# Will this change to a Trainium2 kernel pass its check?

The kernel runs 4 model parts in a row (eva02, gmlpl, whispd, pythia410) on the 8 cores of one Trainium2 chip. It is written with Tile and Bass and kept as a source tree under src/, which a build step joins into one file. The check builds it, runs it in the instruction-level simulator with the race detector on, and compares the outputs with a reference. The source before the change passes.

## The change

~~~diff
--- a/src/common/warm.py
+++ b/src/common/warm.py
@@ -16,14 +16,16 @@
     s.keep(s.primed, k.prime, k.ones)
 class Fill:
     def __init__(self, env):
-        self.env, self.left, self.held = env, [], []
+        self.env, self.first, self.left, self.held = env, [], [], []
     def add(self, work, needs=False):
         self.left.append((work, needs))
+    def urge(self, work):
+        self.first.append((work, False))
     def put(self, s, n=1, banks=(BANK,), hold=False):
-        found = bool(self.left)
-        for i in range(min(n, len(self.left))):
+        found = bool(self.first or self.left)
+        for i in range(min(n, len(self.first) + len(self.left))):
             bank = banks[i % len(banks)]
-            work, needs = self.left.pop(0)
+            work, needs = (self.first or self.left).pop(0)
             self.settle(s, None if needs else bank)
             wait(self.env.nc.tensor, *(s.used.values() if needs else [s.used.get(bank)]))
             body = work(s, bank)
--- a/src/eva02/attention.py
+++ b/src/eva02/attention.py
@@ -6,12 +6,12 @@
 from src.eva02 import config as c
 HALF = c.TOKENS // 2
 class Pipeline:
-    def __init__(self, env, p, k, wave, warmers=0):
-        self.env, self.nc, self.p, self.k, self.w = env, env.nc, p, k, p.w[wave]
+    def __init__(self, env, p, k, warmers=0):
+        self.env, self.nc, self.p, self.k = env, env.nc, p, k
         self.warmers = warmers
-        self.units = [(slot, h) for slot in c.WAVES[wave] for h in range(c.HEADS)]
+        self.units = [(p.w[w], i, h) for w, slots in c.WAVES.items() for i in range(len(slots)) for h in range(c.HEADS)]
         self.n = len(self.units)
-        self.round, self.turn, self.pair_of = 0, 0, []
+        self.round, self.turn, self.pair_of, self.ahead = 0, 0, [], False
     def use(self, s):
         self.s = s
         self.scored, self.top, self.expd, self.normed, self.turned, self.copied, self.valued = ({} for _ in range(7))
@@ -23,16 +23,16 @@
     def give(self, pair, tick):
         self.freed[pair] = tick
     def scores(self, u):
-        slot, h = self.units[u]
+        w, slot, h = self.units[u]
         nc, p, rows = self.nc, self.p, slice(64 * h, 64 * h + 64)
         pair, free = self.take()
         self.pair_of.append(pair)
         ps = self.env.arena.pair(pair, HALF)
         wait(nc.tensor, free)
         for i in range(2):
-            mm = nc.tensor.matmul(ps[:, i, :], lhsT=self.w.q[rows, u // 2 * 128:(u // 2 + 1) * 128], rhs=p.kk[rows, i * HALF:(i + 1) * HALF], start=True, stop=True)
+            mm = nc.tensor.matmul(ps[:, i, :], lhsT=w.q[rows, slot * 128:(slot + 1) * 128], rhs=p.kk[rows, i * HALF:(i + 1) * HALF], start=True, stop=True)
         t = self.scored[u] = self.s.pe(mm)
-        self.s.keep(t, self.w.q, p.kk, self.env.arena.pairs[pair])
+        self.s.keep(t, w.q, p.kk, self.env.arena.pairs[pair])
     def maximum(self, u):
         nc, p, pair = self.nc, self.p, self.pair_of[u]
         wait(nc.vector, self.scored.get(u), self.expd.get(u - 2))
@@ -70,31 +70,44 @@
         self.copied[u] = t
         self.s.keep(t, p.pt[i], self.env.arena.pairs[2])
     def values(self, u):
-        slot, h = self.units[u]
-        nc, p, rows, w = self.nc, self.p, slice(64 * h, 64 * h + 64), self.w
+        w, slot, h = self.units[u]
+        nc, p, rows = self.nc, self.p, slice(64 * h, 64 * h + 64)
         mix = self.env.arena.bank(6, 128)
-        wait(nc.tensor, self.copied.get(u), self.mixed.get(u // 2 - 1))
+        wait(nc.tensor, self.copied.get(u), self.mixed.get(u // 2 - 1), self.s.used.get(6))
         for j in range(c.SLOTS):
             mm = nc.tensor.matmul(mix[rows, :], lhsT=p.v[:, j, rows], rhs=p.pt[u % 2][:, j * 128:(j + 1) * 128], start=j == 0, stop=j == c.SLOTS - 1)
         t = self.valued[u] = self.s.pe(mm)
         self.s.keep(t, p.v, p.pt[u % 2], self.env.arena.pairs[3])
         if h == 1:
-            i = u // 2
             wait(nc.scalar, t)
-            t = self.mixed[i] = self.s.act(nc.scalar.activation(out=w.mixt[:, i * 128:(i + 1) * 128], in_=mix, func=Act.Identity, bias=p.cols("b_v")))
+            t = self.mixed[u // 2] = self.s.act(nc.scalar.activation(out=w.mixt[:, slot * 128:(slot + 1) * 128], in_=mix, func=Act.Identity, bias=p.cols("b_v")))
             self.s.keep(t, w.mixt, p.cols.cols, self.env.arena.pairs[3])
+            for half in range(2):
+                self.env.fill.urge(lambda s, bank, half=half: self.out(s, bank, w, slot, half, u // 2))
+    def out(self, s, bank, w, slot, half, i):
+        nc, p, ps, cols = self.nc, self.p, self.env.arena.bank(bank), slice(half * 512, half * 512 + 512)
+        wait(nc.tensor, self.mixed.get(i) if s is self.s else None)
+        t = s.pe(nc.tensor.matmul(ps, lhsT=w.mixt[:, slot * 128:(slot + 1) * 128], rhs=p.wo[:, cols], start=True, stop=True))
+        yield
+        on_dve = bank % 2 == 0
+        wait(nc.vector if on_dve else nc.scalar, t)
+        u = s.dve(nc.vector.tensor_copy(w.part[:, slot, cols], ps)) if on_dve else s.act(nc.scalar.copy(w.part[:, slot, cols], ps))
+        s.keep(t, w.mixt, p.wo)
+        s.keep(u, w.part)
+        return u
     def run(self, rounds):
         for _ in range(rounds):
-            r, self.round = self.round, self.round + 1
+            r = self.round
             if r == 0:
                 self.scores(0)
                 self.maximum(0)
                 self.exponential(0)
                 self.scores(1)
                 warm(self.env, self.s, self.k, 8)
-            if r + 1 < self.n:
+            if r + 1 < self.n and not self.ahead:
                 self.maximum(r + 1)
                 self.exponential(r + 1)
+            self.round, self.ahead = r + 1, False
             if r + 2 < self.n:
                 self.scores(r + 2)
             self.env.fill.put(self.s) or warm(self.env, self.s, self.k, self.warmers)
@@ -104,23 +117,18 @@
             if 0 <= r - 1 < self.n:
                 self.copy(r - 1)
                 self.values(r - 1)
-    def out(self, i):
-        nc, p, w, s = self.nc, self.p, self.w, self.s
-        pair, free = self.take()
-        ps = self.env.arena.pair(pair)
-        wait(nc.tensor, self.mixed.get(i), free)
-        for h in range(2):
-            mm = nc.tensor.matmul(ps[:, h, :], lhsT=w.mixt[:, i * 128:(i + 1) * 128], rhs=p.wo[:, h * 512:(h + 1) * 512], start=True, stop=True)
-        t = s.pe(mm)
-        wait(nc.vector, t)
-        a = s.dve(nc.vector.tensor_copy(w.part[:, i, 0:512], ps[:, 0, :]))
-        wait(nc.scalar, t)
-        b = s.act(nc.scalar.copy(w.part[:, i, 512:1024], ps[:, 1, :]))
-        self.give(pair, [a, b])
-        s.keep(t, w.mixt, p.wo)
-        s.keep([a, b], w.part, self.env.arena.pairs[pair])
+    def turn_over(self):
+        r, self.round = self.round, self.round + 1
+        self.env.fill.put(self.s)
+        self.copy(r - 1)
+        self.values(r - 1)
+        self.maximum(r + 1)
+        self.scores(r + 2)
+        self.env.fill.put(self.s, 2, (7, 6))
+        self.exponential(r + 1)
+        self.normalize(r)
+        self.transpose(r)
     def finish(self):
         self.run(self.n + 1 - self.round)
-        for i in range(self.w.n):
-            self.out(i)
+        self.env.fill.put(self.s, len(self.env.fill.first), (7, 6, 1, 0))
 
--- a/src/eva02/own.py
+++ b/src/eva02/own.py
@@ -3,7 +3,6 @@
 from src.common.norm import row_apply, row_stats
 from src.common.own import add_rows, seed_rows, sum_rows
 from src.common.section import wait
-from src.common.warm import warm
 from src.eva02 import config as c
 def high(x):
     return x[:].bitcast(BF16)[:, 1::2]
@@ -11,15 +10,19 @@
     ps = env.arena.pair(pair, 512, w.own)
     ticks = sum_rows(env, s, k, ps, w.land, w.n, 16, [(k.ones[:, :w.own], p.brow[0]), (k.ident[:w.own, :w.own], w.xo)])
     s.keep(ticks[-1], w.land, w.xo, p.brow[0], k.picks[16][0], k.ident, k.ones)
-    warm(env, s, k, 6 if w.name == "a" else 0)
     return ticks
-def norm_attention(env, s, k, w, pair, ticks):
+def norm_attention(env, s, k, w, pair, ticks, pipe=None):
     nc = env.nc
     ps = env.arena.pair(pair, 512, w.own)
     t = row_stats(env, s, w.ln, [(ps[:, h, :], ticks[h]) for h in range(2)], c.EPS)
+    if pipe:
+        pipe.maximum(pipe.round + 1)
     for h in range(2):
         wait(nc.scalar, w.ln.read[h])
         copied = s.act(nc.scalar.copy(w.x1[:, h * 512:(h + 1) * 512], ps[:, h, :]))
+    if pipe:
+        pipe.exponential(pipe.round + 1)
+        pipe.ahead = True
     done = row_apply(env, s, w.ln, w.xn[:], w.x1[:], [t, copied])
     s.keep(copied, env.arena.pairs[pair])
     s.keep(done, w.xn, w.x1)
--- a/src/eva02/steps.py
+++ b/src/eva02/steps.py
@@ -54,16 +54,18 @@
     if n:
         with Section(env, "pieces") as s:
             env.fill.put(s, n, banks)
-def attend(env, pipe, rounds=None):
+def attend(env, pipe, rounds=None, turn_over=False):
     with Section(env, "eva_attend") as s:
         pipe.use(s)
         pipe.run(rounds) if rounds else pipe.finish()
-def own_rows(env, k, p, wave, pair, idle=0):
-    pair = pair if isinstance(pair, int) else pair.take()[0]
-    with Section(env, f"eva_own_{wave}") as s:
-        warm(env, s, k, idle)
-        ticks = own.sum_attention(env, s, p, k, p.w[wave], pair)
-        own.norm_attention(env, s, k, p.w[wave], pair, ticks)
+        if turn_over:
+            pipe.turn_over()
+def own_rows(env, k, p, pipe):
+    pair = pipe.take()[0]
+    with Section(env, "eva_own_a") as s:
+        ticks = own.sum_attention(env, s, p, k, p.w["a"], pair)
+        own.norm_attention(env, s, k, p.w["a"], pair, ticks, pipe.use(s))
+        env.fill.put(s, 3, (7, 4))
 def own_norm(env, k, p, wave, pair):
     with Section(env, f"eva_own_{wave}") as s:
         own.norm_attention(env, s, k, p.w[wave], pair, [None, None])
@@ -90,15 +92,17 @@
     if w.n - 1 in slots:
         t = shared_stats.turn_out(env, s, k, w.hst, w.st_rows, 6, st, ready)
         s.keep(t, pairs[3])
-def gate(env, k, p, wave, slots):
+def gate(env, k, p, wave, slots, pair_of):
     with Section(env, f"eva_gate_{wave}") as s:
-        gate_slots(env, s, k, p, p.w[wave], slots)
+        gate_slots(env, s, k, p, p.w[wave], slots, pair_of)
 def gate_and_seeds(env, k, p, pair):
     with Section(env, "eva_gate_b") as s:
+        env.fill.put(s, 1)
         gate_slots(env, s, k, p, p.w["b"], [0], extra=lambda: own.seed_ffn(env, s, p, k, p.w["a"], pair, True))
 def gate_last(env, last):
     with Section(env, "eva_gate_last") as s:
         last.start(s)
+        env.fill.put(s, len(env.fill.left))
 def finish_last(env, last):
     with Section(env, "eva_gate_out") as s:
         last.finish(s)
@@ -119,7 +123,8 @@
         if 0 in slots:
             ps_done, mv = shared_stats.collect(env, s, k, w.st_all, w.mv, w.n, 6, c.EPS)
             s.keep(ps_done, pairs[3])
-            warm(env, s, k, 8)
+            env.fill.put(s, 2)
+            warm(env, s, k, 2)
             ready = ffn.norm_hidden(env, s, p, k, w, mv, (4, 5, 6), ps_done)
             s.keep(s.now("act"), p.cols2.cols)
         used = {}
@@ -137,6 +142,7 @@
     with Section(env, f"eva_out_{wave}") as s:
         warm(env, s, k, idle)
         if wave == "a":
+            env.fill.put(s, 1)
             ps, ticks = own.sum_ffn(env, s, k, w, pair)
             done = own.copy_out(env, s, w, ps, norm.stats(s, ps, ticks, env.arena.pairs[pair]), pair)
             norm.apply(s, w.out, done)
--- a/src/gmlpl/steps.py
+++ b/src/gmlpl/steps.py
@@ -10,8 +10,8 @@
     with Section(env, "gmlp_ahead") as s:
         t = p.cols.turn(env, k.ident, s)
         s.keep(t, pairs[3], p.cols.cols)
-        done = spatial.turn_positions(env, s, p, k, (4, 5))
-        s.keep(done[-2:], pairs[2])
+        done = spatial.turn_positions(env, s, p, k, (2, 3))
+        s.keep(done[-2:], pairs[1])
 def project_in(env, k, p, wave, idle=0, main=True):
     w, pairs = p.w[wave], env.arena.pairs
     with Section(env, f"gmlp_in_{wave}") as s:
--- a/src/schedule.py
+++ b/src/schedule.py
@@ -34,7 +34,7 @@
 TO_DRAM = "R (b a) d -> S b (R a) d"
 def program(env, k, stream, e, g, w, q):
     ea, eb, ga, gb = e.w["a"], e.w["b"], g.w["a"], g.w["b"]
-    pa, pb = Pipeline(env, e, k, "a", 2), Pipeline(env, e, k, "b", 2)
+    pipe = Pipeline(env, e, k, 2)
     e.cols2.clear(env)
     w.cols.clear(env)
     eload.first(env, e, stream)
@@ -46,32 +46,31 @@
     eload.third(env, e, stream)
     gload.weights(env, g, stream)
     with meet(env, "a", ea.land[:]) as m:
-        eva.attend(env, pa)
+        eva.attend(env, pipe, 4, turn_over=True)
         m.scatter(ea.part[:], a=16)
     eva.columns(env, k, e.cols2, w.cols)
     k.select(env)
     with meet(env, "a", ea.rows[:]) as m:
-        eva.attend(env, pb, 3)
-        eva.own_rows(env, k, e, "a", pb)
+        eva.attend(env, pipe, 3)
+        eva.own_rows(env, k, e, pipe)
         m.gather(ea.xn[:], SPREAD, a=16)
     wload.attention_weights(env, w, stream, after=ea.x1)
     wload.output_weights(env, w, stream, "o")
     with meet(env, "b", eb.land[:]) as m:
         eva.low(env, e, "a")
-        eva.attend(env, pb)
+        eva.attend(env, pipe)
         m.scatter(eb.part[:], a=16)
     with meet(env, "a", ea.st_all[:]) as m:
         eva.gate_and_sums(env, k, e, 2)
         m.gather(ea.st_rows[:], STATS)
     wload.ffn_weights(env, w, stream, after=ea.ht)
     with meet(env, "b", eb.rows[:]) as m:
-        eva.pieces(env, len(env.fill.left))
         eva.own_norm(env, k, e, "b", 2)
         m.gather(eb.xn[:], SPREAD, a=16)
+    eva.pieces(env, 3, (7, 6, 0))
     with meet(env, "a", ea.land[:]) as m:
-        eva.down(env, k, e, "a", idle=4)
+        eva.down(env, k, e, "a")
         m.scatter(ea.part[:], a=16)
-    wload.output_weights(env, w, stream, "co", after=ea.hidt)
     eva.gate_and_seeds(env, k, e, 1)
     with meet(env, "a", ga.rows[:], env.y0[0:2]) as m:
         eva.finish(env, k, e, "a", 1, OwnNorm(env, ga))
@@ -79,7 +78,7 @@
         m.gather(ea.out[:], TO_DRAM, a=16)
     last = LastSlot(env, e, k, eb, 0)
     with meet(env, "b", eb.st_all[:]) as m:
-        eva.gate(env, k, e, "b", [1])
+        eva.gate(env, k, e, "b", [1], (0, 2))
         eva.gate_last(env, last)
         gmlp.ahead(env, k, g)
         eva.finish_last(env, last)
@@ -89,6 +88,7 @@
         m.gather(ga.st_rows[:], STATS)
     wenter.residual_rows(env, w)
     eva.store(env, ea)
+    wload.output_weights(env, w, stream, "co")
     pload.values(env, q, stream, 0)
     pload.down(env, q, stream, 0)
     gmlp.project_main(env, k, g, "a")
@@ -127,8 +127,8 @@
         whisp.join(env, k, w, enter)
         m.gather(w.xn2[:], whisp.TO_ALL)
         m.gather(gb.st_rows[:], STATS)
+    eva.columns(env, k, q.cols)
     pythia.turn_keys(env, k, q, pcache.CHUNKS[:3])
-    eva.columns(env, k, q.cols)
     pcache.clear(env, q)
     with meet(env, "a", w.land[:, 0, :], w.y[:]) as m:
         whisp.feed_forward(env, k, w)
--- a/src/whispd/steps.py
+++ b/src/whispd/steps.py
@@ -58,7 +58,7 @@
         seed(env, k, ps, c.OWN, p.brow[1], [(mine, p.hi), (mine, p.lo)])
         def beside():
             prime(env, s, k, Act.Gelu_apprx_tanh)
-            env.fill.put(s, 1)
+            env.fill.put(s, 2, (7, 6))
         t = cross_attention.join(env, s, p, beside)
         u = cross_attention.turn_mix(env, s, p, k, 4, t)
         ticks = back(env, s, ps, p.cmixt, p.wco, u)
~~~

## Review

The diff moves the load wload.output_weights for "co" from before eva.gate_and_seeds to after eva.store in src/schedule.py, and reroutes attention output work through Fill. Where are output_weights, the fill queue and the tile wco defined and used?

~~~text
$ grep -rnE 'output_weights|fill\.|wco|\.used|def wait|Fill\(|hidt|\.first\b' src
src/gmlpl/steps.py:46:        env.fill.put(s, 3, (7, 3, 2))
src/gmlpl/pieces.py:10:            env.fill.add(lambda s, bank, kt=kt: self.turn(s, bank, kt))
src/gmlpl/pieces.py:12:            env.fill.add(lambda s, bank, i=i: self.gate(s, bank, i), needs=i == 0)
src/gmlpl/pieces.py:14:            env.fill.add(lambda s, bank, m=m: self.main(s, bank, m))
src/gmlpl/pieces.py:68:            fill.add(lambda s, bank, m=m: self.mix(s, bank, m))
src/gmlpl/pieces.py:71:                fill.add(lambda s, bank, i=i, h=h: self.partial(s, bank, i, h), needs=i + h == 0)
src/schedule.py:40:    eload.first(env, e, stream)
src/schedule.py:58:    wload.output_weights(env, w, stream, "o")
src/schedule.py:68:        eva.pieces(env, len(env.fill.left))
src/schedule.py:74:    wload.output_weights(env, w, stream, "co", after=ea.hidt)
src/schedule.py:147:        eva.pieces(env, len(env.fill.left))
src/schedule.py:166:        stream, env.fill = Stream(env), Fill(env)
src/common/warm.py:7:    wait(env.nc.tensor, s.used.get(BANK))
src/common/warm.py:28:            wait(self.env.nc.tensor, *(s.used.values() if needs else [s.used.get(bank)]))
src/common/warm.py:41:                s.used[held[0]] = stop.value
src/common/section.py:19:def wait(engine, *ticks):
src/common/section.py:29:        self.lines, self.kept, self.used, self.primed = env.lines, {}, {}, None
src/common/section.py:38:            self.env.fill.settle(self)
src/common/columns.py:5:        self.first, n, self.widths = {}, 0, {}
src/common/columns.py:7:            self.first[name], self.widths[name] = n, width
src/common/columns.py:18:            k, at = ap.shape[0] // width, self.first[name]
src/common/columns.py:33:        return self.cols[:, self.first[name]:self.first[name] + n]
src/common/columns.py:35:        at = self.first[name] + j
src/whispd/source.py:8:            fill.add(lambda s, bank, kt=kt: self.turn(s, bank, kt))
src/whispd/source.py:11:                fill.add(lambda s, bank, g=g, h=h: self.keys(s, bank, g, h), needs=g + h == 0)
src/whispd/source.py:13:            fill.add(lambda s, bank, i=i: self.values(s, bank, i))
src/whispd/plan.py:35:        self.wco = t("w_wco", [128, c.KT, c.D])
src/whispd/steps.py:19:        env.fill.put(s, len(env.fill.left), (7, 5))
src/whispd/steps.py:55:        env.fill.put(s, 2, (7, 6))
src/whispd/steps.py:61:            env.fill.put(s, 1)
src/whispd/steps.py:64:        ticks = back(env, s, ps, p.cmixt, p.wco, u)
src/whispd/steps.py:65:        s.keep(ticks[-1], p.cmixt, p.wco, p.brow[1], p.hi, p.lo, k.own[c.OWN], k.ones)
src/whispd/steps.py:67:        env.fill.put(s, len(env.fill.left), (6, 7))
src/whispd/load.py:19:def output_weights(env, p, stream, name, after=None):
src/whispd/load.py:20:    tile = {"o": p.wo, "co": p.wco}[name]
src/whispd/cross_attention.py:18:    env.fill.put(s, 1, hold=True)
src/whispd/cross_attention.py:25:    env.fill.settle(s)
src/pythia410/steps.py:12:        env.fill.put(s, 2) or warm(env, s, k, 8)
src/pythia410/steps.py:15:        env.fill.put(s, 1) or warm(env, s, k, 2)
src/pythia410/attention.py:14:    env.fill.put(s, 1) or warm(env, s, k, 3)
(57 lines in all)
~~~

The grep placed wco at src/whispd/plan.py line 35, its load at src/whispd/load.py line 19, and fill users in three model folders among the lines shown; the list is cut at 40 of 57 lines. What is the whole order of sections and loads around the moved calls in src/schedule.py?

~~~text
$ cat -n src/schedule.py | sed -n '30,108p'
30	from src.whispd.plan import Plan as WhispPlan
31	from src.whispd.source import Source
32	ZONES = (("const", 1792), ("front", 43520), ("main", 22528), ("wave_a", 33920), ("wave_b", 44288), ("side", 58496), ("link", 8192))
33	ORDERED = {mybir.EngineType.PE, mybir.EngineType.Activation, mybir.EngineType.DVE, mybir.EngineType.Pool}
34	TO_DRAM = "R (b a) d -> S b (R a) d"
35	def program(env, k, stream, e, g, w, q):
36	    ea, eb, ga, gb = e.w["a"], e.w["b"], g.w["a"], g.w["b"]
37	    pa, pb = Pipeline(env, e, k, "a", 2), Pipeline(env, e, k, "b", 2)
38	    e.cols2.clear(env)
39	    w.cols.clear(env)
40	    eload.first(env, e, stream)
41	    wload.mask(env, w)
42	    eload.second(env, e, stream)
43	    wload.source(env, w, stream)
44	    eva.project(env, k, e)
45	    Source(env, w, k, env.fill)
46	    eload.third(env, e, stream)
47	    gload.weights(env, g, stream)
48	    with meet(env, "a", ea.land[:]) as m:
49	        eva.attend(env, pa)
50	        m.scatter(ea.part[:], a=16)
51	    eva.columns(env, k, e.cols2, w.cols)
52	    k.select(env)
53	    with meet(env, "a", ea.rows[:]) as m:
54	        eva.attend(env, pb, 3)
55	        eva.own_rows(env, k, e, "a", pb)
56	        m.gather(ea.xn[:], SPREAD, a=16)
57	    wload.attention_weights(env, w, stream, after=ea.x1)
58	    wload.output_weights(env, w, stream, "o")
59	    with meet(env, "b", eb.land[:]) as m:
60	        eva.low(env, e, "a")
61	        eva.attend(env, pb)
62	        m.scatter(eb.part[:], a=16)
63	    with meet(env, "a", ea.st_all[:]) as m:
64	        eva.gate_and_sums(env, k, e, 2)
65	        m.gather(ea.st_rows[:], STATS)
66	    wload.ffn_weights(env, w, stream, after=ea.ht)
67	    with meet(env, "b", eb.rows[:]) as m:
68	        eva.pieces(env, len(env.fill.left))
69	        eva.own_norm(env, k, e, "b", 2)
70	        m.gather(eb.xn[:], SPREAD, a=16)
71	    with meet(env, "a", ea.land[:]) as m:
72	        eva.down(env, k, e, "a", idle=4)
73	        m.scatter(ea.part[:], a=16)
74	    wload.output_weights(env, w, stream, "co", after=ea.hidt)
75	    eva.gate_and_seeds(env, k, e, 1)
76	    with meet(env, "a", ga.rows[:], env.y0[0:2]) as m:
77	        eva.finish(env, k, e, "a", 1, OwnNorm(env, ga))
78	        m.gather(ga.xn[:], SPREAD, a=16)
79	        m.gather(ea.out[:], TO_DRAM, a=16)
80	    last = LastSlot(env, e, k, eb, 0)
81	    with meet(env, "b", eb.st_all[:]) as m:
82	        eva.gate(env, k, e, "b", [1])
83	        eva.gate_last(env, last)
84	        gmlp.ahead(env, k, g)
85	        eva.finish_last(env, last)
86	        m.gather(eb.st_rows[:], STATS)
87	    with meet(env, "a", ga.st_all[:]) as m:
88	        gmlp.project_in(env, k, g, "a", main=False)
89	        m.gather(ga.st_rows[:], STATS)
90	    wenter.residual_rows(env, w)
91	    eva.store(env, ea)
92	    pload.values(env, q, stream, 0)
93	    pload.down(env, q, stream, 0)
94	    gmlp.project_main(env, k, g, "a")
95	    eva.collect_hidden(env, k, e, "b")
96	    EvaPieces(env, e, k, eb).down(env.fill)
97	    with meet(env, "a", w.land[:, 0, :], ga.land[:], w.xb[:], env.y1[0:2], eb.land[:], w.mg[:]) as m:
98	        gmlp.mix(env, k, g, lambda s: normalize(env, s, eb, None))
99	        m.scatter(g.part3[:], whisp.TO_OWNERS, a=wc.OWN)
100	        gmlp.partials(env, k, g)
101	        m.scatter(ga.part[:], a=16)
102	        whisp.enter_rows(env, k, w, g.bout, 1)
103	        m.gather(w.y1[:], whisp.TO_ALL)
104	        eva.pieces(env, 3, (7, 5))
105	        gmlp.finish(env, k, g, "a", ea.out, 1)
106	        m.gather(ga.out[:], TO_DRAM, a=16)
107	        pload.keys(env, q, stream, pcache.CHUNKS, after=w.xb)
108	        whisp.self_norm(env, k, w)
~~~

The first grep placed wco at src/whispd/plan.py line 35. Where is w_wco placed, and beside which tiles?

~~~text
$ cat -n src/whispd/plan.py | sed -n '1,75p'
1	from src.common.arena import F32
2	from src.common.columns import Columns
3	from src.common.norm import NormBuffers
4	from src.whispd import config as c
5	class Plan:
6	    def __init__(self, env, k):
7	        a, s = env.arena, env.src
8	        t = a["side"].take
9	        self.wckv = t("w_wckv", [128, c.KT, 2, c.COLS])
10	        self.wqkv = t("w_wqkv", [128, c.KT, 3, c.COLS])
11	        env.whisp_kept = a["side"].at
12	        self.wcq = t("w_wcq", [128, c.KT, c.COLS])
13	        self.wup = t("w_wup", [128, c.KT, c.FF])
14	        self.wdown = t("w_wdown", [128, c.FK, c.D])
15	        at = a["side"].at
16	        self.ckt = [t(f"w_ckt{g}", [n, c.SRC]) for g, (_, n) in enumerate(c.GROUPS)]
17	        self.cv = t("w_cv", [128, c.ST, c.COLS])
18	        env.whisp_source = at, a["side"].at
19	        self.bv = t("w_bv", [1, 2, c.COLS])
20	        self.brow = [t(f"w_brow{i}", [1, c.D]) for i in range(3)]
21	        self.mask = t("w_mask", [c.T, c.T])
22	        self.pay = t("w_pay", [c.T, c.PAY], F32)
23	        at = a["side"].at
24	        self.pd = t("w_pd", [c.T, c.D])
25	        self.y2own = t("w_y2own", [c.OWN, c.D])
26	        a["side"].rewind(at)
27	        self.hi = t("w_hi", [c.T, c.D])
28	        self.lo = t("w_lo", [c.T, c.D])
29	        at = env.whisp_outputs = a["side"].at
30	        self.mem = t("w_mem", [128, c.ST, c.D])
31	        self.memt = t("w_memt", [128, c.KT, c.SRC])
32	        end = a["side"].at
33	        a["side"].rewind(at)
34	        self.wo = t("w_wo", [128, c.KT, c.D])
35	        self.wco = t("w_wco", [128, c.KT, c.D])
36	        assert a["side"].at == end
37	        self.hid = t("w_hid", [128, c.FK, c.T])
38	        self.land = t("w_land", [c.T, 1, c.D])
39	        vec = [(n, s("whispd_" + n), 128) for n in ("g_a", "b_a", "g_c", "b_c", "g_m", "b_m", "b_up")]
40	        for n in ("b_q", "b_k", "b_cq", "b_ck"):
41	            vec += [(f"{n}{g}", env.ins["whispd_" + n][x:x + m], m) for g, (x, m) in enumerate(c.GROUPS)]
42	        self.cols = Columns(env, a["side"], "w", 6, vec)
43	        self.tokens(env, k)
44	    def tokens(self, env, k):
45	        zone = env.arena["main"]
46	        zone.rewind(env.main_free)
47	        t = zone.take
48	        at = zone.at
49	        self.mix = t("w_mix", [c.HALF, c.COLS])
50	        zone.rewind(at)
51	        self.pays = t("w_pays", [c.OWN, 8, c.PAY], F32)
52	        zone.rewind(at)
53	        self.x0 = t("w_x0", [c.OWN, c.D])
54	        self.y1 = t("w_y1", [c.OWN, c.D])
55	        self.xn2 = t("w_xn2", [c.OWN, c.D])
56	        at = zone.at
57	        self.y = t("w_y", [c.T, c.D])
58	        env.whisp_y = at, zone.at
59	        zone.rewind(at)
60	        self.xb = t("w_xb", [c.T, c.D])
61	        self.xn = t("w_xn", [c.T, c.D])
62	        self.ln = [NormBuffers(zone, f"w_ln{i}", n, c.D, k.power) for i, n in enumerate((c.T, c.T, c.OWN))]
63	        self.ht = t("w_ht", [128, c.KT, c.T])
64	        self.q = [t(f"w_q{g}", [n, c.T]) for g, (_, n) in enumerate(c.GROUPS)]
65	        self.kt = [t(f"w_kt{g}", [n, c.T]) for g, (_, n) in enumerate(c.GROUPS)]
66	        self.v = t("w_v", [c.T, c.COLS])
67	        self.neg = t("w_neg", [c.T, c.HEADS], F32)
68	        self.sum = t("w_sum", [c.T, c.HEADS], F32)
69	        self.p = t("w_p", [c.HALF, c.HEADS, c.T])
70	        self.pt = t("w_pt", [c.T, c.HEADS, c.HALF])
71	        self.mixt = t("w_mixt", [128, c.KT, c.T])
72	        self.cmixt = t("w_cmixt", [128, c.KT, c.OWN])
73	        self.oh = t("w_oh", [c.OWN, c.D])
74	        self.ol = t("w_ol", [c.OWN, c.D])
75	        self.fm = t("w_fm", [c.OWN, 4, 24], F32)
~~~

The first grep showed source pieces at src/whispd/source.py lines 8 to 13 enter the fill queue. What do turn, keys and values read, write and wait for?

~~~text
$ cat -n src/whispd/source.py | sed -n '1,60p'
1	from concourse.mybir import ActivationFunctionType as Act
2	from src.common.section import wait
3	from src.whispd import config as c
4	class Source:
5	    def __init__(self, env, p, k, fill):
6	        self.env, self.nc, self.p, self.k = env, env.nc, p, k
7	        for kt in range(c.KT):
8	            fill.add(lambda s, bank, kt=kt: self.turn(s, bank, kt))
9	        for g in range(len(c.GROUPS)):
10	            for h in range(2):
11	                fill.add(lambda s, bank, g=g, h=h: self.keys(s, bank, g, h), needs=g + h == 0)
12	        for i in range(c.ST):
13	            fill.add(lambda s, bank, i=i: self.values(s, bank, i))
14	    def turn(self, s, bank, kt):
15	        nc, p = self.nc, self.p
16	        ps = self.env.arena.bank16(bank, c.SRC)
17	        for i in range(c.ST):
18	            tr = nc.tensor.transpose(ps[:, i * 128:(i + 1) * 128], p.mem[:, i, kt * 128:(kt + 1) * 128], self.k.ident[:])
19	        t = s.pe(tr)
20	        yield
21	        wait(nc.scalar, t)
22	        u = s.act(nc.scalar.copy(p.memt[:, kt, :], ps))
23	        s.keep(t, p.mem, self.k.ident)
24	        s.keep(u, p.memt)
25	        return u
26	    def keys(self, s, bank, g, h):
27	        nc, p, (x, m) = self.nc, self.p, c.GROUPS[g]
28	        ps, cols = self.env.arena.bank(bank, 384, m), slice(h * 384, (h + 1) * 384)
29	        for kt in range(c.KT):
30	            mm = nc.tensor.matmul(ps, lhsT=p.wckv[:, kt, 0, x:x + m], rhs=p.memt[:, kt, cols], start=kt == 0, stop=kt == c.KT - 1)
31	        t = s.pe(mm)
32	        yield
33	        wait(nc.scalar, t)
34	        u = s.act(nc.scalar.activation(out=p.ckt[g][:, cols], in_=ps, func=Act.Identity, bias=p.cols(f"b_ck{g}")))
35	        s.keep(t, p.wckv, p.memt)
36	        s.keep(u, p.ckt[g], p.cols.cols)
37	        return u
38	    def values(self, s, bank, i):
39	        nc, p = self.nc, self.p
40	        ps = self.env.arena.bank(bank, c.COLS)
41	        nc.tensor.matmul(ps, lhsT=self.k.ones[:], rhs=p.bv[:, 1, :], start=True, stop=False)
42	        for kt in range(c.KT):
43	            mm = nc.tensor.matmul(ps, lhsT=p.memt[:, kt, i * 128:(i + 1) * 128], rhs=p.wckv[:, kt, 1, :], start=False, stop=kt == c.KT - 1)
44	        t = s.pe(mm)
45	        yield
46	        wait(nc.scalar, t)
47	        u = s.act(nc.scalar.copy(p.cv[:, i, :], ps))
48	        s.keep(t, p.memt, p.wckv, self.k.ones, p.bv)
49	        s.keep(u, p.cv)
50	        return u
~~~

The reads show wo and wco sharing bytes with mem and memt (plan lines 29 to 36), so six turns must precede the "o" load and all keys and values the "co" load. Open hazards: that count, PSUM banks 0 to 7 shared by pieces, the wait that out pieces lose, norm order. How does src/common/warm.py order and settle pieces?

~~~text
$ cat -n src/common/warm.py | sed -n '1,60p'
1	from src.common.section import wait
2	BANK = 7
3	def warm(env, s, k, n):
4	    if not n:
5	        return None
6	    from_ident = k.ident[:].unsqueeze(1).to_broadcast([128, 4, 128])
7	    wait(env.nc.tensor, s.used.get(BANK))
8	    for _ in range(n):
9	        mm = env.nc.tensor.matmul(env.arena.bank(BANK), lhsT=k.ident[:], rhs=from_ident, start=True, stop=True)
10	    t = s.pe(mm)
11	    s.keep(t, k.ident, *env.arena.homes([BANK]))
12	    return t
13	def prime(env, s, k, func):
14	    wait(env.nc.scalar, s.primed)
15	    s.primed = s.act(env.nc.scalar.activation(out=k.prime[:], in_=k.ones[:, :1], func=func))
16	    s.keep(s.primed, k.prime, k.ones)
17	class Fill:
18	    def __init__(self, env):
19	        self.env, self.left, self.held = env, [], []
20	    def add(self, work, needs=False):
21	        self.left.append((work, needs))
22	    def put(self, s, n=1, banks=(BANK,), hold=False):
23	        found = bool(self.left)
24	        for i in range(min(n, len(self.left))):
25	            bank = banks[i % len(banks)]
26	            work, needs = self.left.pop(0)
27	            self.settle(s, None if needs else bank)
28	            wait(self.env.nc.tensor, *(s.used.values() if needs else [s.used.get(bank)]))
29	            body = work(s, bank)
30	            next(body)
31	            self.held.append((bank, body))
32	            if not hold:
33	                self.settle(s, bank)
34	        return found
35	    def settle(self, s, bank=None):
36	        for held in [h for h in self.held if bank in (None, h[0])]:
37	            self.held.remove(held)
38	            try:
39	                next(held[1])
40	            except StopIteration as stop:
41	                s.used[held[0]] = stop.value
42	                s.keep(stop.value, *self.env.arena.homes([held[0]]))
~~~

The diff rewrites Pipeline. The open question is which banks scores, transposes and values use, and which waits guard each bank there.

~~~text
$ cat -n src/eva02/attention.py | sed -n '1,80p'
1	from concourse.mybir import AluOpType as Alu
2	from concourse.mybir import ActivationFunctionType as Act
3	from src.common.env import AX
4	from src.common.section import wait
5	from src.common.warm import warm
6	from src.eva02 import config as c
7	HALF = c.TOKENS // 2
8	class Pipeline:
9	    def __init__(self, env, p, k, wave, warmers=0):
10	        self.env, self.nc, self.p, self.k, self.w = env, env.nc, p, k, p.w[wave]
11	        self.warmers = warmers
12	        self.units = [(slot, h) for slot in c.WAVES[wave] for h in range(c.HEADS)]
13	        self.n = len(self.units)
14	        self.round, self.turn, self.pair_of = 0, 0, []
15	    def use(self, s):
16	        self.s = s
17	        self.scored, self.top, self.expd, self.normed, self.turned, self.copied, self.valued = ({} for _ in range(7))
18	        self.mixed, self.freed = {}, [None, None]
19	        return self
20	    def take(self):
21	        pair, self.turn = self.turn % 2, self.turn + 1
22	        return pair, self.freed[pair]
23	    def give(self, pair, tick):
24	        self.freed[pair] = tick
25	    def scores(self, u):
26	        slot, h = self.units[u]
27	        nc, p, rows = self.nc, self.p, slice(64 * h, 64 * h + 64)
28	        pair, free = self.take()
29	        self.pair_of.append(pair)
30	        ps = self.env.arena.pair(pair, HALF)
31	        wait(nc.tensor, free)
32	        for i in range(2):
33	            mm = nc.tensor.matmul(ps[:, i, :], lhsT=self.w.q[rows, u // 2 * 128:(u // 2 + 1) * 128], rhs=p.kk[rows, i * HALF:(i + 1) * HALF], start=True, stop=True)
34	        t = self.scored[u] = self.s.pe(mm)
35	        self.s.keep(t, self.w.q, p.kk, self.env.arena.pairs[pair])
36	    def maximum(self, u):
37	        nc, p, pair = self.nc, self.p, self.pair_of[u]
38	        wait(nc.vector, self.scored.get(u), self.expd.get(u - 2))
39	        t = self.top[u] = self.s.dve(nc.vector.tensor_reduce(out=p.neg[u % 2][:], in_=self.env.arena.pair(pair, HALF), axis=AX.XY, op=Alu.max, negate=True))
40	        self.s.keep(t, p.neg[u % 2], self.env.arena.pairs[pair])
41	    def exponential(self, u):
42	        nc, p, pair, i = self.nc, self.p, self.pair_of[u], u % 2
43	        wait(nc.scalar, self.top.get(u), self.turned.get(u - 2))
44	        t = self.expd[u] = self.s.act(nc.scalar.activation(out=p.p[i][:].rearrange("p (i n) -> p i n", i=2), in_=self.env.arena.pair(pair, HALF), func=Act.Exp, bias=p.neg[i][:], accum_out=p.sum[i][:]))
45	        self.give(pair, t)
46	        self.s.keep(t, p.neg[i], p.p[i], p.sum[i], self.env.arena.pairs[pair])
47	    def normalize(self, u):
48	        nc, p, i = self.nc, self.p, u % 2
49	        wait(nc.vector, self.expd.get(u))
50	        wait(nc.vector, self.s.dve(nc.vector.reciprocal(p.sum[i][:], p.sum[i][:])))
51	        t = self.normed[u] = self.s.dve(nc.vector.tensor_scalar(out=p.p[i][:], in0=p.p[i][:], scalar1=p.sum[i][:], scalar2=None, op0=Alu.mult))
52	        self.s.keep(t, p.p[i], p.sum[i])
53	    def transpose(self, u):
54	        nc, p = self.nc, self.p
55	        pt = self.env.arena.bank16(4 + u % 2, c.TOKENS)
56	        wait(nc.tensor, self.normed.get(u), self.copied.get(u - 2))
57	        for j in range(c.SLOTS):
58	            mm = nc.tensor.transpose(pt[:, j * 128:(j + 1) * 128], p.p[u % 2][:, j * 128:(j + 1) * 128], self.k.ident[:])
59	        t = self.turned[u] = self.s.pe(mm)
60	        self.s.keep(t, p.p[u % 2], self.k.ident, self.env.arena.pairs[2])
61	    def copy(self, u):
62	        nc, p, i = self.nc, self.p, u % 2
63	        pt = self.env.arena.bank16(4 + i, c.TOKENS)
64	        if u % 3 == 0 or self.env.fill.left:
65	            wait(nc.vector, self.turned.get(u), self.valued.get(u - 2))
66	            t = self.s.dve(nc.vector.tensor_copy(p.pt[i][:], pt))
67	        else:
68	            wait(nc.scalar, self.turned.get(u), self.valued.get(u - 2))
69	            t = self.s.act(nc.scalar.copy(p.pt[i][:], pt))
70	        self.copied[u] = t
71	        self.s.keep(t, p.pt[i], self.env.arena.pairs[2])
72	    def values(self, u):
73	        slot, h = self.units[u]
74	        nc, p, rows, w = self.nc, self.p, slice(64 * h, 64 * h + 64), self.w
75	        mix = self.env.arena.bank(6, 128)
76	        wait(nc.tensor, self.copied.get(u), self.mixed.get(u // 2 - 1))
77	        for j in range(c.SLOTS):
78	            mm = nc.tensor.matmul(mix[rows, :], lhsT=p.v[:, j, rows], rhs=p.pt[u % 2][:, j * 128:(j + 1) * 128], start=j == 0, stop=j == c.SLOTS - 1)
79	        t = self.valued[u] = self.s.pe(mm)
80	        self.s.keep(t, p.v, p.pt[u % 2], self.env.arena.pairs[3])
~~~

The diff alters gate, own_rows and down. The open question is which banks and pairs each section of src/eva02/steps.py uses beside the fill pieces.

~~~text
$ cat -n src/eva02/steps.py | sed -n '50,129p'
50	            wait(env.nc.tensor, free)
51	            free = cols.turn(env, k.ident, s)
52	            s.keep(free, cols.cols, env.arena.pairs[3])
53	def pieces(env, n, banks=(7, 6)):
54	    if n:
55	        with Section(env, "pieces") as s:
56	            env.fill.put(s, n, banks)
57	def attend(env, pipe, rounds=None):
58	    with Section(env, "eva_attend") as s:
59	        pipe.use(s)
60	        pipe.run(rounds) if rounds else pipe.finish()
61	def own_rows(env, k, p, wave, pair, idle=0):
62	    pair = pair if isinstance(pair, int) else pair.take()[0]
63	    with Section(env, f"eva_own_{wave}") as s:
64	        warm(env, s, k, idle)
65	        ticks = own.sum_attention(env, s, p, k, p.w[wave], pair)
66	        own.norm_attention(env, s, k, p.w[wave], pair, ticks)
67	def own_norm(env, k, p, wave, pair):
68	    with Section(env, f"eva_own_{wave}") as s:
69	        own.norm_attention(env, s, k, p.w[wave], pair, [None, None])
70	def low(env, p, wave):
71	    with Section(env, f"eva_low_{wave}") as s:
72	        own.low(env, s, p.w[wave])
73	def gate_slots(env, s, k, p, w, slots, pair_of=(0, 1, 0), extra=None, beside=None):
74	    pairs = env.arena.pairs
75	    g = ffn.Gate(env, s, p, k, w, {i: pair_of[i] for i in slots})
76	    ready = None
77	    if 0 in slots:
78	        ready = turn_slots(env, s, k, w.rows, w.ht, (4, 5, 6), p.cols2, "g_m", "b_m", (1, 3, 5), g.block, extra=extra)
79	        s.keep(ready[-3:], pairs[2], pairs[3])
80	        s.keep(ready, p.cols2.cols)
81	    else:
82	        for kt in range(c.KT):
83	            g.block(kt)
84	    prime(env, s, k, Act.Silu)
85	    env.rank_on(env.nc.vector)
86	    for i in slots:
87	        st = g.activate(i)
88	    if beside:
89	        beside()
90	    if w.n - 1 in slots:
91	        t = shared_stats.turn_out(env, s, k, w.hst, w.st_rows, 6, st, ready)
92	        s.keep(t, pairs[3])
93	def gate(env, k, p, wave, slots):
94	    with Section(env, f"eva_gate_{wave}") as s:
95	        gate_slots(env, s, k, p, p.w[wave], slots)
96	def gate_and_seeds(env, k, p, pair):
97	    with Section(env, "eva_gate_b") as s:
98	        gate_slots(env, s, k, p, p.w["b"], [0], extra=lambda: own.seed_ffn(env, s, p, k, p.w["a"], pair, True))
99	def gate_last(env, last):
100	    with Section(env, "eva_gate_last") as s:
101	        last.start(s)
102	def finish_last(env, last):
103	    with Section(env, "eva_gate_out") as s:
104	        last.finish(s)
105	def gate_and_sums(env, k, p, pair):
106	    w = p.w["b"]
107	    with Section(env, "eva_gate_a") as s:
108	        ticks = []
109	        def sums():
110	            ticks.extend(own.sum_attention(env, s, p, k, w, pair))
111	            s.keep(ticks, env.arena.pairs[pair])
112	        gate_slots(env, s, k, p, p.w["a"], range(2), beside=sums)
113	def down(env, k, p, wave, slots=None, idle=0):
114	    w, pairs = p.w[wave], env.arena.pairs
115	    slots = range(w.n) if slots is None else slots
116	    with Section(env, f"eva_down_{wave}") as s:
117	        warm(env, s, k, idle)
118	        ready = None
119	        if 0 in slots:
120	            ps_done, mv = shared_stats.collect(env, s, k, w.st_all, w.mv, w.n, 6, c.EPS)
121	            s.keep(ps_done, pairs[3])
122	            warm(env, s, k, 8)
123	            ready = ffn.norm_hidden(env, s, p, k, w, mv, (4, 5, 6), ps_done)
124	            s.keep(s.now("act"), p.cols2.cols)
125	        used = {}
126	        for i in slots:
127	            used[i] = ffn.down_slot(env, s, p, w, i, i % 2, ready, used.get(i - 2))
128	def collect_hidden(env, k, p, wave):
129	    w = p.w[wave]
~~~

Those lines showed that a piece waits on the used entry of its own bank, or on all of used if it was added with needs, and that scores, transposes and values use pairs 0 and 1, banks 4 and 5, bank 6. The new out writes w.part while scores still read q. Where do the EVA plan tiles part, q, mixt, land, x1 and rows lie in each zone?

~~~text
$ grep -rnE '^(WAVES|TOKENS|SLOTS|HEADS|KT|D|F|FF|COLS|GROUPS|ST|SRC|OWN) ?=|rewind|at = |\bself\.[a-z0-9_]+ = (t|take|z|zone\.take)\(|(WAVES|TOKENS|SLOTS|HEADS|KT).*=' src/eva02
src/eva02/config.py:2:SLOTS = len(ORDER)
src/eva02/config.py:3:TOKENS = 128 * SLOTS
src/eva02/config.py:4:D = 1024
src/eva02/config.py:5:KT = D // 128
src/eva02/config.py:6:HEADS = 2
src/eva02/config.py:8:COLS = HEADS * HD
src/eva02/config.py:9:FF = 336
src/eva02/config.py:12:WAVES = {"a": (0, 1), "b": (2, 3, 4)}
src/eva02/front.py:35:                dst = p.csx[:, i].rearrange("p s (h e two) -> p s h e two", h=c.HEADS, two=2)[:, :, :, :, two]
src/eva02/plan.py:11:        self.ht = t("e_ht", [128, c.KT, c.TOKENS])
src/eva02/plan.py:13:        self.cs = t("e_cs", [128, 2, c.SLOTS, 32])
src/eva02/plan.py:14:        self.csx = t("e_csx", [128, 2, c.SLOTS, 128])
src/eva02/plan.py:15:        self.ga16 = t("e_ga16", [128, 2, c.KT])
src/eva02/plan.py:16:        self.ga = t("e_ga", [128, 2, c.KT], F32)
src/eva02/plan.py:17:        self.raw = t("e_rawk", [128, c.TOKENS])
src/eva02/plan.py:20:        a["front"].rewind()
src/eva02/plan.py:21:        self.wgu = t("e_wgu", [128, c.KT, 2, c.FF])
src/eva02/plan.py:22:        self.wdown = t("e_wdown", [c.FFW, c.FFK, c.D])
src/eva02/plan.py:25:        self.bgu = t("e_bgu", [1, 2, c.FF])
src/eva02/plan.py:31:        self.cos = t("e_cos", [128, c.TOKENS])
src/eva02/plan.py:32:        self.sin = t("e_sin", [128, c.TOKENS])
src/eva02/plan.py:33:        self.rot = t("e_rot", [128, 128])
src/eva02/plan.py:35:        self.bq8 = t("e_bq8", [128, 1], F32)
src/eva02/plan.py:36:        self.kk = t("e_kk", [128, c.TOKENS])
src/eva02/plan.py:37:        self.v = t("e_v", [128, c.SLOTS, c.COLS])
src/eva02/plan.py:42:        self.wo = t("e_wo", [128, c.D])
src/eva02/plan.py:49:        self.land = t(f"e_land_{w}", [128, n, c.D])
src/eva02/plan.py:50:        self.rows = t(f"e_rows_{w}", [128, n, c.D])
src/eva02/plan.py:51:        self.ht = t(f"e_ht2_{w}", [128, c.KT, n * 128])
src/eva02/plan.py:52:        self.part = t(f"e_part_{w}", [128, n, c.D])
src/eva02/plan.py:53:        self.raw = t(f"e_raw_{w}", [128, n * 128])
src/eva02/plan.py:54:        self.q = t(f"e_q_{w}", [128, n * 128])
src/eva02/plan.py:55:        self.mixt = t(f"e_mixt_{w}", [128, n * 128])
src/eva02/plan.py:56:        self.xo = t(f"e_xo_{w}", [own, c.D])
src/eva02/plan.py:57:        self.x1 = t(f"e_x1_{w}", [own, c.D], F32)
src/eva02/plan.py:58:        self.xn = t(f"e_xn2_{w}", [own, c.D])
src/eva02/plan.py:60:        self.hid = t(f"e_hid_{w}", [128, n, c.FF])
src/eva02/plan.py:61:        self.hst = t(f"e_hst_{w}", [128, n, STATS], F32)
src/eva02/plan.py:62:        self.st_rows = t(f"e_str_{w}", [n * STATS, 128], F32)
src/eva02/plan.py:63:        self.st_all = t(f"e_sta_{w}", [n * STATS, 8, 128], F32)
(43 lines in all)
~~~

The grep gave waves of 2 and 3 slots with 2 heads, so 10 units, and takes in plan lines 11 to 63, with the rewind of the front zone at line 20. From those lines: do part, q and mixt share bytes with each other?

~~~text
$ cat -n src/eva02/plan.py | sed -n '6,72p'
6	    def __init__(self, env, k):
7	        a, s = env.arena, env.src
8	        t = a["front"].take
9	        self.x = [t(f"e_x{i}", [128, c.D]) for i in range(c.SLOTS)]
10	        self.xn = [t(f"e_xn{i}", [128, c.D]) for i in range(c.SLOTS)]
11	        self.ht = t("e_ht", [128, c.KT, c.TOKENS])
12	        self.wk, self.wq, self.wv = (t(f"e_w{n}", [128, c.KT, c.COLS]) for n in "kqv")
13	        self.cs = t("e_cs", [128, 2, c.SLOTS, 32])
14	        self.csx = t("e_csx", [128, 2, c.SLOTS, 128])
15	        self.ga16 = t("e_ga16", [128, 2, c.KT])
16	        self.ga = t("e_ga", [128, 2, c.KT], F32)
17	        self.raw = t("e_rawk", [128, c.TOKENS])
18	        self.ln1 = [NormBuffers(a["front"], f"e_ln1_{i}", 128, c.D, k.power) for i in range(c.SLOTS)]
19	        self.turnsin = [t("e_turnsin0", [128, c.TOKENS])]
20	        a["front"].rewind()
21	        self.wgu = t("e_wgu", [128, c.KT, 2, c.FF])
22	        self.wdown = t("e_wdown", [c.FFW, c.FFK, c.D])
23	        t = a["main"].take
24	        self.brow = [None, t("e_brow1", [1, c.D])]
25	        self.bgu = t("e_bgu", [1, 2, c.FF])
26	        self.silu = [t(f"e_silu{i}", [128, c.FF]) for i in range(2)]
27	        vec = [(n, s("eva02_" + n), 128) for n in ("g_m", "b_m")] + [(n, s("eva02_" + n), c.FFW) for n in ("g_hid", "b_hid")]
28	        self.cols2 = Columns(env, a["main"], "e2", 6, vec)
29	        env.main_free = a["main"].at
30	        self.brow[0] = t("e_brow0", [1, c.D])
31	        self.cos = t("e_cos", [128, c.TOKENS])
32	        self.sin = t("e_sin", [128, c.TOKENS])
33	        self.rot = t("e_rot", [128, 128])
34	        self.turnsin.append(t("e_turnsin1", [128, 384]))
35	        self.bq8 = t("e_bq8", [128, 1], F32)
36	        self.kk = t("e_kk", [128, c.TOKENS])
37	        self.v = t("e_v", [128, c.SLOTS, c.COLS])
38	        self.neg = [t(f"e_neg{i}", [128, 1], F32) for i in range(2)]
39	        self.sum = [t(f"e_sum{i}", [128, 1], F32) for i in range(2)]
40	        self.p = [t(f"e_p{i}", [128, c.TOKENS]) for i in range(2)]
41	        self.pt = [t(f"e_pt{i}", [128, c.TOKENS]) for i in range(2)]
42	        self.wo = t("e_wo", [128, c.D])
43	        self.w = {w: Wave(env, a["wave_" + w], k, w) for w in c.WAVES}
44	        self.cols = Columns(env, a["main"], "e", 6, [(n, s("eva02_" + n), 128) for n in ("b_q", "b_k", "b_v")])
45	class Wave:
46	    def __init__(self, env, zone, k, w):
47	        t, n, own = zone.take, len(c.WAVES[w]), c.own_rows(w)
48	        self.name, self.slots, self.own, self.n = w, c.WAVES[w], own, n
49	        self.land = t(f"e_land_{w}", [128, n, c.D])
50	        self.rows = t(f"e_rows_{w}", [128, n, c.D])
51	        self.ht = t(f"e_ht2_{w}", [128, c.KT, n * 128])
52	        self.part = t(f"e_part_{w}", [128, n, c.D])
53	        self.raw = t(f"e_raw_{w}", [128, n * 128])
54	        self.q = t(f"e_q_{w}", [128, n * 128])
55	        self.mixt = t(f"e_mixt_{w}", [128, n * 128])
56	        self.xo = t(f"e_xo_{w}", [own, c.D])
57	        self.x1 = t(f"e_x1_{w}", [own, c.D], F32)
58	        self.xn = t(f"e_xn2_{w}", [own, c.D])
59	        self.ln = NormBuffers(zone, f"e_ln2_{w}", own, c.D, k.power)
60	        self.hid = t(f"e_hid_{w}", [128, n, c.FF])
61	        self.hst = t(f"e_hst_{w}", [128, n, STATS], F32)
62	        self.st_rows = t(f"e_str_{w}", [n * STATS, 128], F32)
63	        self.st_all = t(f"e_sta_{w}", [n * STATS, 8, 128], F32)
64	        self.mv = t(f"e_mv_{w}", [128, n, 2], F32)
65	        self.hidt = t(f"e_hidt_{w}", [c.FFW, c.FFK, n * 128])
66	        self.out = env.arena["link"].take(f"e_out_{w}", [own, c.D])
~~~

Plan lines 49 to 55 take part, q and mixt one after another without rewind, so they share no bytes with each other. The last hunk puts two pieces with banks 7 and 6 inside cross_attention.join; the first grep showed a held piece at line 18 of that file. Which banks does join use around beside?

~~~text
$ cat -n src/whispd/cross_attention.py | sed -n '1,75p'
1	from concourse.mybir import AluOpType as Alu
2	from concourse.mybir import ActivationFunctionType as Act
3	from src.common.arena import BF16
4	from src.common.env import AX
5	from src.common.section import wait
6	from src.whispd import config as c
7	def attend(env, s, p, k, queries):
8	    nc, a = env.nc, env.arena
9	    stats = p.pay[:, c.COLS // 2:]
10	    out = a.bank(6, c.COLS, c.T).rearrange("p (h e) -> p h e", h=c.HEADS)
11	    scored, expd, turned, copied, valued = [], [], [], [], []
12	    wait(nc.tensor, queries)
13	    for h in range(c.HEADS):
14	        g, r = c.head_rows(h)
15	        for i in range(2):
16	            mm = nc.tensor.matmul(a.pair(h, 384, c.T)[:, i, :], lhsT=p.q[g][r:r + 64, :], rhs=p.ckt[g][r:r + 64, i * 384:(i + 1) * 384], start=True, stop=True)
17	        scored.append(s.pe(mm))
18	    env.fill.put(s, 1, hold=True)
19	    for h in range(c.HEADS):
20	        ps = a.pair(h, 384, c.T)
21	        wait(nc.vector, scored[h])
22	        top = s.dve(nc.vector.tensor_reduce(out=stats[:, h:h + 1], in_=ps, axis=AX.XY, op=Alu.max, negate=True))
23	        wait(nc.scalar, top)
24	        expd.append(s.act(nc.scalar.activation(out=p.cp[h][:].rearrange("p (i n) -> p i n", i=2), in_=ps, func=Act.Exp, bias=stats[:, h:h + 1], accum_out=stats[:, 3 + h:4 + h])))
25	    env.fill.settle(s)
26	    def turn(h):
27	        pt = a.bank16(2 * h, c.ST * c.T).rearrange("p (s t) -> p s t", s=c.ST)
28	        wait(nc.tensor, expd[h])
29	        for i in range(c.ST):
30	            tr = nc.tensor.transpose(pt[:, i, :], p.cp[h][:, i * 128:(i + 1) * 128], k.ident[:c.T, :c.T])
31	        turned.append(s.pe(tr))
32	        wait(nc.vector, turned[h], valued[h - 2] if h > 1 else None)
33	        copied.append(s.dve(nc.vector.tensor_copy(p.cpt[h % 2][:], pt)))
34	    def values(h):
35	        wait(nc.tensor, copied[h])
36	        for i in range(c.ST):
37	            mm = nc.tensor.matmul(out[:, h, :], lhsT=p.cpt[h % 2][:, i, :], rhs=p.cv[:, i, h * 64:(h + 1) * 64], start=i == 0, stop=i == c.ST - 1)
38	        valued.append(s.pe(mm))
39	    turn(0), turn(1), values(0), turn(2), values(1), values(2)
40	    wait(nc.vector, expd)
41	    r = s.dve(nc.vector.reciprocal(p.sum[:], stats[:, 3:6]))
42	    wait(nc.vector, r, valued[-1])
43	    done = s.dve(nc.vector.tensor_tensor(out=p.pay[:, :c.COLS // 2].bitcast(BF16).rearrange("p (h e) -> p h e", h=c.HEADS), in0=out, in1=p.sum[:].unsqueeze(2).to_broadcast([c.T, c.HEADS, 64]), op=Alu.mult))
44	    s.keep(valued[-1], *p.q, *p.ckt, p.cv, *p.cp, *p.cpt, k.ident)
45	    s.keep(done, p.pay, p.sum, *a.pairs[:4])
46	    return done
47	def join(env, s, p, beside):
48	    nc = env.nc
49	    stats = p.pays[:, :, c.COLS // 2:].rearrange("p (i j) s -> p i j s", i=2)
50	    neg, tot = stats[:, :, :, 0:3], stats[:, :, :, 3:6]
51	    view = lambda i, n: p.fm[:, i, :n * 12].rearrange("p (i j s) -> p i j s", i=n, j=4)
52	    low, w, den = view(0, 1), view(1, 2), view(2, 1)
53	    both = [c.OWN, 2, 4, 3]
54	    def dve(inst):
55	        t = s.dve(inst)
56	        wait(nc.vector, t)
57	        return t
58	    dve(nc.vector.tensor_tensor(out=low, in0=neg[:, 0:1], in1=neg[:, 1:2], op=Alu.min))
59	    t = dve(nc.vector.tensor_tensor(out=w, in0=low.to_broadcast(both), in1=neg, op=Alu.subtract))
60	    wait(nc.scalar, t)
61	    wait(nc.vector, s.act(nc.scalar.activation(out=p.fm[:, 1, :], in_=p.fm[:, 1, :], func=Act.Exp)))
62	    beside()
63	    dve(nc.vector.tensor_tensor(out=w, in0=w, in1=tot, op=Alu.mult))
64	    dve(nc.vector.tensor_tensor(out=den, in0=w[:, 0:1], in1=w[:, 1:2], op=Alu.add))
65	    dve(nc.vector.reciprocal(p.fm[:, 3, :12], p.fm[:, 2, :12]))
66	    dve(nc.vector.tensor_tensor(out=w, in0=w, in1=view(3, 1).to_broadcast(both), op=Alu.mult))
67	    for i in range(2):
68	        share = p.fm[:, 1, i * 12:(i + 1) * 12].rearrange("p (j h) -> p j h", j=4).unsqueeze(3).to_broadcast([c.OWN, 4, 3, 64])
69	        heads = p.pays[:, 4 * i:4 * i + 4, :c.COLS // 2].bitcast(BF16).rearrange("p j (h e) -> p j h e", h=3)
70	        t = s.dve(nc.vector.tensor_tensor(out=p.cmix[:, i, :].rearrange("p (j h e) -> p j h e", j=4, h=3), in0=heads, in1=share, op=Alu.mult))
71	    wait(nc.vector, t)
72	    done = s.dve(nc.vector.tensor_tensor(out=p.cmix[:, 0, :], in0=p.cmix[:, 0, :], in1=p.cmix[:, 1, :], op=Alu.add))
73	    s.keep(done, p.pays, p.fm)
74	    return done
75	def turn_mix(env, s, p, k, bank, ready, free=None):
~~~

The lines of join (47 to 74) showed DVE and ACT work and no bank, so beside opens no bank clash inside join; the caller is still open. From the hunk on gate_last: which banks and pairs do LastSlot and ffn open, since the piece in bank 7 and turns in 2 and 3 now run between start and finish?

~~~text
$ grep -rnE 'class LastSlot|pairs?\(|bank(16)?\(|self\.pair|pairs\[|, \([0-9], [0-9]' src/eva02/ffn.py
9:        self.env, self.s, self.p, self.w, self.pair_of, self.done = env, s, p, w, pair_of, {}
13:                nc.tensor.matmul(env.arena.pair(pair, c.FF)[:, g, :], lhsT=k.ones[:], rhs=p.bgu[:, g, :], start=True, stop=False)
17:        ps = self.env.arena.pair(self.pair_of[i], c.FF)
25:        first, *rest = self.pair_of
33:        t = s.act(nc.scalar.activation(out=p.silu[i % 2][:], in_=self.env.arena.pair(self.pair_of[i], c.FF)[:, 0, :], func=Act.Silu))
38:        ps = self.env.arena.pair(self.pair_of[i], c.FF)
43:        s.keep(hid, self.env.arena.pairs[self.pair_of[i]], p.silu[i % 2])
48:class LastSlot:
50:        self.env, self.p, self.k, self.w, self.pair, self.i = env, p, k, w, pair, w.n - 1
52:        self.gate = Gate(self.env, s, self.p, self.k, self.w, {self.i: self.pair})
56:        s.keep([self.gate.done[self.i], self.gate.silu(self.i)], self.env.arena.pairs[self.pair])
60:        s.keep(shared_stats.turn_out(self.env, s, self.k, self.w.hst, self.w.st_rows, 6, st), self.env.arena.pairs[3])
73:        ps = a.bank16(banks[j], w.n * 128, c.FFW)
89:    ps = a.pair(pair)
101:    s.keep([x, y], a.pairs[pair], w.part)
~~~

In src/eva02/ffn.py lines 48 to 60 LastSlot keeps its one pair from start to finish, pair 0 by schedule line 80, so banks 2, 3, 4, 5 and 7 do not touch it. Still open from the diff is the caller of join: does anything in src/whispd/steps.py use bank 6 or 7 there without a wait on the new piece?

~~~text
$ cat -n src/whispd/steps.py | sed -n '22,82p'
22	    with Section(env, "whisp_self") as s:
23	        ready = turn(env, s, p, k, p.xn, p.ht, (4, 6), "g_a", "b_a", None)
24	        warm(env, s, k, 3)
25	        s.keep(ready, p.xn)
26	        prime(env, s, k, Act.Exp)
27	        got = self_attention.project(env, s, p, k, ready)
28	        self_attention.attend(env, s, p, k, *got)
29	def cross_enter(env, k, p, beside):
30	    with Section(env, "whisp_cross_in") as s:
31	        ps = env.arena.pair(0, 384, c.T)
32	        seed(env, k, ps, c.T, p.brow[0], [(k.ident[:c.T, :c.T], p.xb)])
33	        s.keep(self_attention.turn_mix(env, s, p, k, 5), p.mixt)
34	        s.keep(s.now("pe"), p.brow[0], p.xb, k.ones, env.arena.pairs[0])
35	        beside(s)
36	def cross_attend(env, k, p):
37	    a = env.arena
38	    with Section(env, "whisp_cross") as s:
39	        ps = a.pair(0, 384, c.T)
40	        ticks = back(env, s, ps, p.mixt, p.wo, None)
41	        s.keep(ticks[-1], p.mixt, p.wo)
42	        t = norm_sum(env, s, p.ln[1], ps, ticks, p.hi, p.xn)
43	        warm(env, s, k, 6)
44	        ready = turn(env, s, p, k, p.xn, p.ht, (4, 6), "g_c", "b_c", t)
45	        low = low_part(env, s, ps, p.hi, p.lo)
46	        s.keep(ready, p.xn)
47	        prime(env, s, k, Act.Exp)
48	        qs = heads_t(env, s, p, p.q, p.wcq, p.ht, (2, 3), "b_cq", 0.125, ready=ready)
49	        s.keep(s.now("pe"), p.wcq, p.ht)
50	        cross_attention.attend(env, s, p, k, [qs, low, ready])
51	def join(env, k, p, other):
52	    a = env.arena
53	    with Section(env, "whisp_join") as s:
54	        prime(env, s, k, Act.Exp)
55	        env.fill.put(s, 2, (7, 6))
56	        ps = a.pair(0, 384, c.OWN)
57	        mine = k.own[c.OWN][:]
58	        seed(env, k, ps, c.OWN, p.brow[1], [(mine, p.hi), (mine, p.lo)])
59	        def beside():
60	            prime(env, s, k, Act.Gelu_apprx_tanh)
61	            env.fill.put(s, 1)
62	        t = cross_attention.join(env, s, p, beside)
63	        u = cross_attention.turn_mix(env, s, p, k, 4, t)
64	        ticks = back(env, s, ps, p.cmixt, p.wco, u)
65	        s.keep(ticks[-1], p.cmixt, p.wco, p.brow[1], p.hi, p.lo, k.own[c.OWN], k.ones)
66	        t = norm_sum(env, s, p.ln[2], ps, ticks, p.oh, p.xn2)
67	        env.fill.put(s, len(env.fill.left), (6, 7))
68	        low = low_part(env, s, ps, p.oh, p.ol)
69	        other.out(s, 5, other.stats(s))
70	        s.keep(t, p.xn2)
71	        s.keep(low, a.pairs[0])
72	def feed_forward(env, k, p, idle=0):
73	    with Section(env, "whisp_ffn") as s:
74	        warm(env, s, k, idle)
75	        ready = turn(env, s, p, k, p.xn, p.ht, (4, 6), "g_m", "b_m", None)
76	        s.keep(s.now("pe"), p.xn)
77	        prime(env, s, k, Act.Gelu_apprx_tanh)
78	        hid = ffn.up(env, s, p, (0, 1, 2), ready)
79	        warm(env, s, k, 1)
80	        ffn.down_partial(env, s, p, 2, hid, ready)
81	        s.keep(hid, env.arena.pairs[0], env.arena.pairs[1])
82	def seed_finish(env, k, p):
~~~

In src/whispd/steps.py lines 55 to 69, the two pieces of beside use banks 7 and 6 while join holds pair 0 and bank 4, and line 67 goes through put, which waits on used; the banks inside other.stats and other.out were not shown. Also still open: turn_positions, the swapped pythia columns, and the section code that orders kept tiles. Does the check pass, with six turns before the "o" load and nothing left before "co"?

## Verdict

1. The change makes one ten-unit pipeline, turns output projections into urgent pieces, delays Source pieces and moves the "co" load. 2. wo and wco rewind onto mem and memt (plan 29-36). Turns run in rounds 0, 1, 2, 5 and 6; rounds 3, 4 and 7 serve output pieces. own_rows then runs one output, the sixth turn and the first keys piece, before the "o" load. 3. Sources hold 6 turns, 4 keys (cross_attention 68-69 shows three heads; two groups are likely) and 6 values. Of the 9 left, round 8 takes one, pieces three, down two, gate_and_seeds one, finish one, gate_last the last. The "co" load follows. 4. Bank 6 was guarded by mixed; values now also waits for used.get(6), and out waits for mixed. Bank 4 in own_rows is free, since copy(6) ran in round 7; bank 5 still holds unit 7. 5. In turn_over, maximum(5), scores(6), exponential(5) and transpose(4) keep their waits on expd(3), freed, turned(3) and copied(2). Unit 9 lies in pair 1 while own sums use pair 0; ahead prevents a repeat. 6. part, q and mixt are separate (plan 52-55). 7. LastSlot holds pair 0; slot 1 uses pair 2, turn_positions banks 2 and 3. 8. Open: section ordering of kept tiles, turn_positions, other.out and the pythia columns swap; each likely harmless. The heaviest risk, the memt overlap, comes out clean.

Forecast: passes.

## The check

~~~text
tile_stack_eva02_gmlpl_whispd_pythia410.py: 50 modules, 2692 lines
Relative error of output 0 in the simulator: 5.331e-03
Relative error of output 1 in the simulator: 6.434e-03
Relative error of output 2 in the simulator: 7.829e-03
Relative error of output 3 in the simulator: 8.282e-03
1 passed
~~~

## What the pass rests on

The check passed with four outputs within 8.3e-03, so the answer holds. The count that lets six turns precede the "o" load over w_mem is the candidate for a break. Does src/common place tiles that share bytes as plain addresses?

~~~text
$ grep -rnE 'def |tile|release|class |alloc' src/common/arena.py
7:class Zone:
8:    def __init__(self, nc, name, start, end):
10:    def take(self, name, shape, dtype=BF16):
16:        tensor = self.nc.alloc_sbuf_tensor_at(name, list(shape), dtype, offset=self.at)
20:    def rewind(self, to=None):
22:class Arena:
23:    def __init__(self, nc, zones):
26:        self.slab = nc.alloc_sbuf_tensor("arena", [128, TOP - nc.sbuf_base], U8)
32:        self.pairs = [nc.alloc_psum_tensor(f"banks{i}", [128, 1 + (i < 3), 512], F32) for i in range(5)]
33:    def __getitem__(self, name):
35:    def homes(self, banks):
37:    def bank(self, i, n=512, rows=128):
39:    def bank16(self, i, n=1024, rows=128):
41:    def pair(self, i, n=512, rows=128):
~~~

The open question is what src/common/section.py does with the ticks and tiles given to keep, which decides how a late turn of w_mem would fail.

~~~text
$ cat -n src/common/section.py | sed -n '1,75p'
1	from collections import namedtuple
2	Tick = namedtuple("Tick", "line n")
3	class Line:
4	    def __init__(self, tc, name, step=1):
5	        self.sem, self.step, self.n = tc.alloc_semaphore(name), step, 0
6	    def mark(self, inst):
7	        inst.then_inc(self.sem, self.step)
8	        self.n += self.step
9	        return Tick(self, self.n)
10	    @property
11	    def now(self):
12	        return Tick(self, self.n)
13	def flat(ticks):
14	    for t in ticks:
15	        if isinstance(t, (list, tuple)) and not isinstance(t, Tick):
16	            yield from flat(t)
17	        elif t is not None:
18	            yield t
19	def wait(engine, *ticks):
20	    top = {}
21	    for t in flat(ticks):
22	        if t.n > top.get(t.line, 0):
23	            top[t.line] = t.n
24	    for line, n in top.items():
25	        engine.wait_ge(line.sem, n)
26	class Section:
27	    def __init__(self, env, name):
28	        self.env, self.name, self.done = env, name, {}
29	        self.lines, self.kept, self.used, self.primed = env.lines, {}, {}, None
30	    def __enter__(self):
31	        for line in self.lines.values():
32	            line.n = 0
33	        self.guard = self.env.tc.tile_critical(name=self.name, done=self.done)
34	        self.guard.__enter__()
35	        return self
36	    def __exit__(self, *error):
37	        if error[0] is None:
38	            self.env.fill.settle(self)
39	            for (_, line), (tensor, n) in self.kept.items():
40	                self.done.setdefault((line.sem, n), []).append(tensor[:])
41	            for line in self.lines.values():
42	                if line.n:
43	                    self.done.setdefault((line.sem, line.n), [])
44	        return self.guard.__exit__(*error)
45	    def pe(self, inst):
46	        return self.lines["pe"].mark(inst)
47	    def act(self, inst):
48	        return self.lines["act"].mark(inst)
49	    def dve(self, inst):
50	        return self.lines["dve"].mark(inst)
51	    def pool(self, inst):
52	        return self.lines["pool"].mark(inst)
53	    def now(self, name):
54	        return self.lines[name].now
55	    def keep(self, ticks, *tensors):
56	        for tick in flat([ticks]):
57	            for tensor in tensors:
58	                key = tensor.name, tick.line
59	                if tick.n > self.kept.get(key, (None, 0))[1]:
60	                    self.kept[key] = tensor, tick.n
~~~

Arena lines 10 to 16 place tensors at plain offsets, and section lines 36 to 43 hand Tile the kept tensors with their counts, so Tile orders sections by bytes in program order, likely. With only one piece run in own_rows, does the sixth turn read w_mem after the "o" load took those bytes?

The count of three pieces in own_rows of src/eva02/steps.py guards w_mem. Urgent output pieces pass ahead of Source pieces, so rounds 0 to 7 run five turns, and own_rows must run one output piece, then the sixth turn, before output_weights "o" writes w_wo over w_mem. With a count of one, only the output piece runs there. The sixth turn moves into a later section, behind that load in program order, and its transposes should read bytes last written through w_wo instead of w_mem.

~~~diff
--- a/src/eva02/steps.py
+++ b/src/eva02/steps.py
@@ -65,7 +65,7 @@
     with Section(env, "eva_own_a") as s:
         ticks = own.sum_attention(env, s, p, k, p.w["a"], pair)
         own.norm_attention(env, s, k, p.w["a"], pair, ticks, pipe.use(s))
-        env.fill.put(s, 3, (7, 4))
+        env.fill.put(s, 1, (7, 4))
 def own_norm(env, k, p, wave, pair):
     with Section(env, f"eva_own_{wave}") as s:
         own.norm_attention(env, s, k, p.w[wave], pair, [None, None])
~~~

Bad read: the build likely succeeds, then the simulator stops at the transpose of w_mem in src/whispd/source.py line 18, potentially conflicting with w_wo, on likely all eight workers.

~~~text
tile_stack_eva02_gmlpl_whispd_pythia410.py: 50 modules, 2692 lines
Relative error of output 0 in the simulator: 5.331e-03
Relative error of output 1 in the simulator: 6.434e-03
Relative error of output 2 in the simulator: 7.868e-02
Relative error of output 3 in the simulator: 8.322e-02
E   AssertionError: relative error 7.867923e-02 > 2e-2 in output 2
E   assert 0.07867923456057992 < 0.02
1 failed
~~~

## Why

In src/whispd/plan.py, w_wo and w_wco are taken from the rewound start of w_mem and w_memt. The changed own_rows in src/eva02/steps.py runs an output piece, the sixth turn and the first keys piece before the "o" load, and the check passed. With a count of one, the sixth turn came after that load; outputs 2 and 3 rose to 7.868e-02 and 8.322e-02, while 0 and 1 kept their errors. That fits the turn reading w_mem after w_wo was loaded, but the Source pieces behind it moved too, so the run does not isolate the turn.

The try slipped in forecasting a stop at the transpose: the run reached the comparison and failed on output 2.

The check held with all six turns of w_mem ahead of the "o" load, as before the change, and failed with the sixth behind it.

Read before the verdict: src/schedule.py:30-108, src/whispd/plan.py:1-75, src/whispd/source.py:1-60, src/common/warm.py:1-60, src/eva02/attention.py:1-80, src/eva02/steps.py:50-129, src/eva02/plan.py:6-72, src/whispd/cross_attention.py:1-75, src/whispd/steps.py:22-82.
